# Will this change to a Trainium2 kernel pass its check?

The kernel runs 3 model parts in a row (stable3, qwenmoe, mobilellm) on the 8 cores of one Trainium2 chip. It is written with Tile and Bass and kept as a source tree under src/, which a build step joins into one file. The check builds it, runs it in the instruction-level simulator with the race detector on, and compares the outputs with a reference. The source before the change passes.

## The change

~~~diff
--- a/src/common/consts.py
+++ b/src/common/consts.py
@@ -1,15 +1,15 @@
 import numpy as np
 from concourse import bass
 from concourse.masks import make_identity
-from src.common.base import BF, CORES, F32, P, Buf
+from src.common.base import BF, CORES, F32, P, Bank, Buf
 EPS = 1e-06
 BUFFERS = [
     Buf("c.eye", (P,), BF, "setup", "end"),
     Buf("c.ones", (P,), BF, "setup", "end"),
     Buf("c.who", (4,), F32, "setup", "end"),
     Buf("c.eps", (1,), F32, "setup", "end"),
-    Buf("c.spare", (1,), F32, "setup", "end", 1),
 ]
+BANKS = [Bank("warm", 1, (512,))]
 def who_table():
     table = np.zeros((CORES, P, 4), np.float32)
     table[0::2, :, 0] = 1.0
@@ -22,10 +22,11 @@
     nc.vector.memset(cx.ones[:], 1.0)
     cx.eps = cx.arena.sb("c.eps")
     nc.vector.memset(cx.eps[:], EPS)
-    cx.spare = cx.arena.sb("c.spare")
+def identify(cx):
+    nc = cx.nc
+    cx.pool_id, cx.dve_id = nc.gpsimd.partition_id(), nc.vector.partition_id()
     cx.who = cx.arena.sb("c.who")
     table = nc.inline_tensor(who_table(), name="who_table")
-    cx.pid = nc.scalar.partition_id()
-    nc.scalar.dma_start(out=cx.who[:], in_=table[bass.ds(cx.pid, 1), :, :].rearrange("c p f -> (c p) f"))
+    nc.gpsimd.dma_start(out=cx.who[:], in_=table[bass.ds(cx.pool_id, 1), :, :].rearrange("c p f -> (c p) f"))
     cx.is_even = cx.who[:, 0:1]
 
--- a/src/common/tables.py
+++ b/src/common/tables.py
@@ -1,8 +1,5 @@
-from src.common.base import ACT
-def preload(cx, func):
-    cx.nc.scalar.activation(cx.spare[:], cx.eps[:1], func)
 def silu(cx):
-    preload(cx, ACT.Silu)
+    cx.nc.scalar.preload_act_table_set("silu_and_others")
 def log_exp(cx):
-    preload(cx, ACT.Ln)
+    cx.nc.scalar.preload_act_table_set("natural_log_exp_and_others")
 
--- /dev/null
+++ b/src/common/warm.py
@@ -0,0 +1,5 @@
+def warm(cx, count, columns=128):
+    bank = cx.arena.ps("warm")
+    for _ in range(count):
+        cx.nc.tensor.matmul(bank[:, :columns], cx.eye[:], cx.eye[:, :columns], start=True, stop=True)
+
--- a/src/mobilellm/mlp.py
+++ b/src/mobilellm/mlp.py
@@ -26,7 +26,8 @@
     bank = a.ps("m.down")
     for j in range(J):
         for m in range(M):
-            nc.tensor.matmul(bank[:, j], cx.stream["m.down"][:, m, j::J], cx.m_hid[:, m], start=m == 0, stop=m == M - 1)
+            w = cx.stream["m.down"][:, m, 128 * j : 128 * (j + 1)]
+            nc.tensor.matmul(bank[:, j], w, cx.m_hid[:, m], start=m == 0, stop=m == M - 1)
     cx.stream.retire("m.down")
     cx.m_part = a.sb("m.part")
     nc.vector.tensor_copy(cx.m_part[:], bank[:])
--- a/src/mobilellm/oproj.py
+++ b/src/mobilellm/oproj.py
@@ -6,7 +6,7 @@
     for j in range(J):
         for c in range(6):
             rows = 128 if c < 3 else 64
-            nc.tensor.matmul(bank[:, j], w[:rows, c, j::J], cx.m_mix[:rows, c], start=c == 0, stop=c == 5)
+            nc.tensor.matmul(bank[:, j], w[:rows, c, 128 * j : 128 * (j + 1)], cx.m_mix[:rows, c], start=c == 0, stop=c == 5)
     cx.stream.retire("m.wo")
     cx.x3_part = a.sb("x3.part")
     out = cx.x3_part[:].rearrange("p (j t) -> p j t", t=12)
--- a/src/mobilellm/output.py
+++ b/src/mobilellm/output.py
@@ -6,7 +6,7 @@
     nc = cx.nc
     cx.y2_own = cx.arena.sb("y2.own")
     flat = cx.x3[:].rearrange("p j t -> p (j t)")
-    nc.gpsimd.tensor_copy(cx.y2_own[:], flat[:, bass.ds(nc.gpsimd.partition_id() * 54, 54)])
+    nc.gpsimd.tensor_copy(cx.y2_own[:], flat[:, bass.ds(cx.pool_id * 54, 54)])
 def share(cx):
     part = cx.m_part[:].rearrange("p j t -> p (j t)").rearrange("p (S f) -> p S f", S=8)
     cx.y2_slots = cx.exchange.send("y2.slots", part)
@@ -18,7 +18,7 @@
     cx.y2 = cx.exchange.send("y2", mine[:])[:].rearrange("p S f -> p (S f)").rearrange("p (j t) -> p j t", j=J)
 def rows(cx):
     y = cx.arena.sb("m.y")
-    view = y[:].rearrange("t (p j) -> t j p", j=J)
+    view = y[:].rearrange("t (j p) -> t j p", p=128)
     def place(i, n, bank):
         (cx.nc.scalar.copy if i else cx.nc.vector.tensor_copy)(view[:, i : i + n], bank)
     to_rows(cx, ["m.out0", "m.out3"], [cx.y2[:, j] for j in range(J)], 5, place)
--- a/src/mobilellm/plan.py
+++ b/src/mobilellm/plan.py
@@ -3,24 +3,24 @@
 from src.common.stream import Load, pieces
 from src.mobilellm.config import COUPLES, D, E, G, HID, J, KV, M, Q, ROWS, S, T
 BUFFERS = [
-    Buf("m.g", (2, J), BF, "setup", "m.mlp"),
-    Buf("m.cs", (2, 32), BF, "setup", "prepare"),
+    Buf("m.grows", (128,), BF, "s.norm", "prepare", 2 * J),
+    Buf("m.g", (2, J), BF, "prepare", "m.mlp"),
+    Buf("m.cs", (2, 32), BF, "s.norm", "prepare"),
     Buf("m.rope", (2, 2, 128), BF, "prepare", "m.rotate"),
     Buf("m.roll", (3, 64), BF, "prepare", "prepare"),
     Buf("m.pick", (KV, ROWS), BF, "prepare", "m.newvals", 12),
     Buf("m.qblk", (COUPLES, ROWS), BF, "prepare", "m.scores"),
     Buf("m.kT", (COUPLES, S + 2), BF, "m.keys", "m.scores"),
     Buf("m.own", (J, 12), F32, "m.qkv", "m.oproj"),
-    Buf("m.xg", (J, 12), BF, "m.qkv", "m.newvals"),
-    Buf("m.sq", (J, 12), BF, "m.qkv", "m.newvals"),
-    Buf("m.r", (12,), F32, "m.qkv", "m.newvals"),
-    Buf("m.rcol", (1,), F32, "m.newvals", "m.newvals", 12),
-    Buf("m.qk", (7, 12), BF, "prepare", "m.rotate"),
+    Buf("m.xg", (J, 12), BF, "m.qkv", "m.qkv"),
+    Buf("m.sq", (J, 12), BF, "m.qkv", "m.qkv"),
+    Buf("m.r", (12,), F32, "m.qkv", "m.qkv"),
+    Buf("m.qkv", (9, 12), BF, "prepare", "m.newvals"),
     Buf("m.v", (KV * E,), BF, "m.newvals", "m.newvals", 12),
     Buf("m.vrows", (E,), BF, "m.newvals", "m.values", ROWS),
-    Buf("m.top", (4,), F32, "m.scores", "m.weights", ROWS),
-    Buf("m.exp", (S + 2,), F32, "m.scores", "m.weights", ROWS),
-    Buf("m.prob", (S + 2,), BF, "m.scores", "m.weights", ROWS),
+    Buf("m.top", (4,), F32, "m.softmax", "m.weights", ROWS),
+    Buf("m.exp", (S + 2,), F32, "m.softmax", "m.weights", ROWS),
+    Buf("m.prob", (S + 2,), BF, "m.softmax", "m.weights", ROWS),
     Buf("m.diag", (ROWS,), BF, "m.weights", "m.values", ROWS),
     Buf("m.pT", (2, ROWS), BF, "m.weights", "m.values", 96),
     Buf("m.mix", (6, 12), BF, "m.values", "m.oproj"),
@@ -45,9 +45,9 @@
     Bank("m.kT1", 1, (5, S), BF),
     Bank("m.kT2", 2, (5, S), BF),
     Bank("m.stats", 3, (12,)),
-    Bank("m.rcol", 4, (1,), F32, 12),
-    Bank("m.qk", 2, (7, 12)),
-    Bank("m.v", 5, (KV * E,), F32, 12),
+    Bank("m.gT", 6, (2 * J,), BF),
+    Bank("m.qkv", 2, (9, 12)),
+    Bank("m.v", 5, (KV * E,), BF, 12),
     Bank("m.newk", 1, (2, 12)),
     Bank("m.rope", 3, (6, 12)),
     Bank("m.vrows", 5, (E,), F32, ROWS),
@@ -64,7 +64,7 @@
     Bank("m.out3", 3, (8, 128), BF, T),
 ]
 def _rows(name):
-    return lambda ins: ins[f"mobilellm_{name}"][:, :].rearrange("(p j) f -> p j f", j=J)
+    return lambda ins: ins[f"mobilellm_{name}"][:, :].rearrange("(j p) f -> p j f", p=128)
 def _cache(name, half):
     def source(ins):
         past = ins[f"mobilellm_{name}_past"][6 * half : 6 * half + 6, :, :, :]
--- a/src/mobilellm/prepare.py
+++ b/src/mobilellm/prepare.py
@@ -2,11 +2,16 @@
 from src.mobilellm.config import COUPLES, E, J, KV, ROWS, S, SCALE
 def load(cx):
     nc, a = cx.nc, cx.arena
-    cx.m_g, cx.m_cs = a.sb("m.g"), a.sb("m.cs")
+    cx.m_grows, cx.m_cs = a.sb("m.grows"), a.sb("m.cs")
     for i, name in enumerate(("mobilellm_g_a", "mobilellm_g_m")):
-        nc.gpsimd.dma_start(out=cx.m_g[:, i], in_=cx.ins[name].rearrange("(p j) -> p j", j=J))
+        nc.gpsimd.dma_start(out=cx.m_grows[J * i : J * (i + 1)], in_=cx.ins[name].rearrange("(j p) -> j p", p=128))
     for i, name in enumerate(("mobilellm_cos", "mobilellm_sin")):
         nc.gpsimd.dma_start(out=cx.m_cs[:, i], in_=cx.ins[name][0:1, :].to_broadcast([128, 32]))
+def gains(cx):
+    bank = cx.arena.ps("m.gT")
+    cx.nc.tensor.transpose(bank[:], cx.m_grows[:], cx.eye[: 2 * J, : 2 * J])
+    cx.m_g = cx.arena.sb("m.g")
+    cx.nc.vector.tensor_copy(cx.m_g[:].rearrange("p i j -> p (i j)"), bank[:])
 def rope_matrix(cx):
     nc = cx.nc
     cx.m_rope = cx.arena.sb("m.rope")
@@ -31,9 +36,9 @@
     for kv in range(KV):
         out = cx.m_pick[:, kv].rearrange("b (c k g) -> b c k g", k=KV, g=3)[:, :, kv]
         nc.gpsimd.tensor_copy(out, cx.eye[:12, :12].unsqueeze(2).to_broadcast([12, 12, 3]))
-    cx.m_qblk, cx.m_qk = cx.arena.sb("m.qblk"), cx.arena.sb("m.qk")
+    cx.m_qblk, cx.m_qkv = cx.arena.sb("m.qblk"), cx.arena.sb("m.qkv")
     nc.gpsimd.memset(cx.m_qblk[:], 0.0)
-    nc.gpsimd.memset(cx.m_qk[64:, 5:7], 0.0)
+    nc.gpsimd.memset(cx.m_qkv[64:, 6:9], 0.0)
 def pair(c, half):
     return 3 * c + half if c < 12 else 3 * (c - 12) + 2 + 18 * half
 def keys(cx):
--- a/src/mobilellm/qkv.py
+++ b/src/mobilellm/qkv.py
@@ -1,5 +1,5 @@
 from src.common.base import ACT, ALU
-from src.common.norms import row_rms, rsqrt
+from src.common.norms import row_rms
 from src.common.views import strided
 from src.mobilellm.config import D, E, G, J, KV, ROWS, S
 def tokens(cx):
@@ -9,33 +9,31 @@
     nc.scalar.activation(cx.m_sq[:], cx.x2[:], ACT.Square)
     nc.scalar.copy(cx.m_own[:], cx.x2[:])
 def _weights(cx, m, j):
-    q, k = cx.stream["m.q"][:, j], cx.stream["m.k"][:, j]
-    if m < 4:
-        return q[:, 128 * m : 128 * (m + 1)]
-    return k[:, 0:128] if m == 4 else q[:, 512:576] if m == 5 else k[:, 128:192]
+    name, lo, hi = [*[("q", 128 * i, 128 * i + 128) for i in range(4)], ("k", 0, 128), ("v", 0, 128), ("q", 512, 576), ("k", 128, 192), ("v", 128, 192)][m]
+    return cx.stream[f"m.{name}"][:, j, lo:hi]
 def project(cx):
     nc, a = cx.nc, cx.arena
-    bank, cx.m_r = a.ps("m.qk"), a.sb("m.r")
-    for m in range(7):
-        rows = 128 if m < 5 else 64
+    bank, cx.m_r = a.ps("m.qkv"), a.sb("m.r")
+    for m in range(9):
+        rows = 128 if m < 6 else 64
         for j in range(J):
             nc.tensor.matmul(bank[:rows, m], _weights(cx, m, j), cx.m_xg[:, j], start=j == 0, stop=j == J - 1)
         if m == 0:
             row_rms(cx, cx.m_r[:], a.ps("m.stats")[:], cx.m_sq, J, D)
-    cx.stream.retire("m.q", "m.k")
-    for rows, span in ((128, slice(0, 5)), (64, slice(5, 7))):
+    cx.stream.retire("m.q", "m.k", "m.v")
+    for rows, span in ((128, slice(0, 6)), (64, slice(6, 9))):
         n = span.stop - span.start
         r = cx.m_r[:rows].unsqueeze(1).to_broadcast([rows, n, 12])
-        nc.vector.tensor_tensor(cx.m_qk[:rows, span], bank[:rows, span], r, ALU.mult)
+        nc.vector.tensor_tensor(cx.m_qkv[:rows, span], bank[:rows, span], r, ALU.mult)
 TURNS = [
     (slice(0, 2), 0, slice(0, 3, 2), 0, 0),
     (slice(0, 1), 1, slice(1, 2), 0, 0),
     (slice(1, 3), 1, slice(0, 3, 2), 1, 1),
     (slice(2, 3), 0, slice(1, 2), 1, 1),
-    (slice(3, 6, 2), 0, slice(3, 6, 2), 0, 1),
+    (slice(3, 7, 3), 0, slice(3, 6, 2), 0, 1),
     (slice(3, 4), 1, slice(4, 5), 0, 1),
 ]
-KEY_TURNS = [(slice(4, 5), 0, slice(0, 1), 0, 0), (slice(4, 5), 1, slice(0, 1), 1, 1), (slice(6, 7), 0, slice(1, 2), 0, 1)]
+KEY_TURNS = [(slice(4, 5), 0, slice(0, 1), 0, 0), (slice(4, 5), 1, slice(0, 1), 1, 1), (slice(7, 8), 0, slice(1, 2), 0, 1)]
 def rotate(cx):
     nc, a = cx.nc, cx.arena
     qbank, kbank = a.ps("m.rope"), a.ps("m.newk")
@@ -43,7 +41,7 @@
         for src, half, to, first, last in turns:
             out = slice(64 * first, 64 * last + 64)
             w = cx.m_rope[:, which, half, : out.stop - out.start]
-            nc.tensor.matmul(bank[out, to], w, cx.m_qk[:, src], start=True, stop=True)
+            nc.tensor.matmul(bank[out, to], w, cx.m_qkv[:, src], start=True, stop=True)
     flat, step = cx.m_qblk[:].rearrange("p c r -> p (c r)"), ROWS + KV * G
     nc.scalar.copy(cx.m_kT[:, 0:12, S], kbank[:, 0])
     for half in range(2):
@@ -56,15 +54,10 @@
             nc.vector.tensor_copy(strided(flat[p], base, [[step, n], [1, G]]), src.rearrange("p g b -> p b g"))
 def new_values(cx):
     nc, a = cx.nc, cx.arena
-    rbank, vbank = a.ps("m.rcol"), a.ps("m.v")
-    for j in range(J):
-        nc.tensor.matmul(rbank[:], cx.m_sq[:, j], cx.ones[:, 0:1], start=j == 0, stop=j == J - 1)
-    for j in range(J):
-        nc.tensor.matmul(vbank[:], cx.m_xg[:, j], cx.stream["m.v"][:, j], start=j == 0, stop=j == J - 1)
-    cx.stream.retire("m.v")
-    rcol, v = a.sb("m.rcol"), a.sb("m.v")
-    rsqrt(cx, rcol[:], rbank[:], 1.0 / D, cx.eps[:12])
-    nc.vector.tensor_scalar(v[:], vbank[:], rcol[:], None, ALU.mult)
+    vbank, v = a.ps("m.v"), a.sb("m.v")
+    nc.tensor.transpose(vbank[:, 0:128], cx.m_qkv[:, 5], cx.eye[:])
+    nc.tensor.transpose(vbank[:, 128:192], cx.m_qkv[:64, 8], cx.eye[:64, :64])
+    nc.scalar.copy(v[:], vbank[:])
     bank = a.ps("m.vrows")
     for kv in range(KV):
         nc.tensor.matmul(bank[:], cx.m_pick[:, kv], v[:, E * kv : E * (kv + 1)], start=kv == 0, stop=kv == KV - 1)
--- a/src/qwenmoe/down.py
+++ b/src/qwenmoe/down.py
@@ -1,9 +1,7 @@
 from src.common.evac import spread
 from src.common.matmul import accumulate
-from src.qwenmoe.config import A, EXPERTS, J, NEXT, NEXT_T, ROWS
+from src.qwenmoe.config import A, EXPERTS, J, NEXT_T, ROWS
 PLACES = [("q.y0", 0, 5), ("q.y1", 5, 4), ("q.y2", 9, 4), ("q.y3", 13, 3)]
-def _columns(w, j):
-    return w[:, j:NEXT:A] if j < A else w[:, NEXT + 128 * (j - A) : NEXT + 128 * (j - A + 1)]
 def _jobs(cx, e, c, blocks):
     rows = ROWS[c]
     w = cx.stream[f"q.down{e}{c}"][:rows]
@@ -11,7 +9,7 @@
         for j in range(first, first + n):
             if j in blocks:
                 out, first_of_bank = cx.q_banks[name][:, j - first], e == 0 and c == 0 and j == first
-                yield out, _columns(w, j), cx.q_hid[:rows, e, c], first_of_bank, e == EXPERTS - 1 and c == 2
+                yield out, w[:, 128 * j : 128 * (j + 1)], cx.q_hid[:rows, e, c], first_of_bank, e == EXPERTS - 1 and c == 2
 def down(cx):
     cx.q_banks = {name: cx.arena.ps(name) for name, _, _ in PLACES}
     for e in range(EXPERTS):
--- a/src/qwenmoe/norm.py
+++ b/src/qwenmoe/norm.py
@@ -15,7 +15,7 @@
         nc.tensor.matmul(bank[:, e], cx.q_gates[:, e : e + 1].to_broadcast([T, 128]), cx.eye[:T, :T], start=True, stop=True)
     cx.q_gatesB, cx.q_pick = a.sb("q.gatesB"), a.sb("q.pick")
     nc.vector.tensor_copy(cx.q_gatesB[:], bank[:])
-    nc.gpsimd.tensor_copy(cx.q_pick[:], cx.eye[:T, bass.ds(nc.gpsimd.partition_id() // 2 * 12, 12)])
+    nc.gpsimd.tensor_copy(cx.q_pick[:], cx.eye[:T, bass.ds(cx.pool_id // 2 * 12, 12)])
 def norm(cx):
     nc, a = cx.nc, cx.arena
     cx.q_xg, cx.q_sq = a.sb("q.xg"), a.sb("q.sq")
--- a/src/qwenmoe/output.py
+++ b/src/qwenmoe/output.py
@@ -1,14 +1,15 @@
 from src.common.base import ALU
 from src.common.exchange import fold
 from src.common.transpose import to_rows
-from src.qwenmoe.config import A, J, NEXT, T
+from src.qwenmoe.config import A, J
 def share(cx):
     cx.x2_slots = cx.exchange.send("x2", cx.x2_part[:])
 def take(cx):
     cx.x2 = bank = cx.arena.ps("x2.sum")
     fold(cx, bank[:], cx.x2_slots, last=False)
     for j in range(A):
-        cx.nc.tensor.matmul(bank[:, j], cx.y0[:, j:NEXT:A], cx.q_pick[:], start=False, stop=j == A - 1, skip_group_check=True)
+        block = cx.y0[:, 128 * j : 128 * (j + 1)]
+        cx.nc.tensor.matmul(bank[:, j], block, cx.q_pick[:], start=False, stop=j == A - 1, skip_group_check=True)
 def send_rest(cx):
     cx.y1_slots = cx.exchange.send("y1.slots", cx.q_part[:].rearrange("p (R j) t -> p R (j t)", R=8))
 def sum_rest(cx):
@@ -16,19 +17,12 @@
     bank, mine = a.ps("y1.sum"), a.sb("y1.mine")
     fold(cx, bank[:], cx.y1_slots)
     nc.vector.tensor_copy(mine[:], bank[:])
-    cx.y1 = cx.exchange.send("y1", mine[:])[:].rearrange("p R (j t) -> p (R j) t", t=T)
+    cx.y1 = cx.exchange.send("y1", mine[:])[:].rearrange("p R (j t) -> p (R j) t", j=2)
 def rows(cx):
-    cx.q_y = y = cx.arena.sb("q.y")
-    def view(tile, i, n):
-        if i < A:
-            return tile[:, :NEXT].rearrange("t (p j) -> t j p", j=A)[:, i : i + n]
-        return tile[:, NEXT + 128 * (i - A) : NEXT + 128 * (i - A + n)].rearrange("t (j p) -> t j p", p=128)
+    y = cx.arena.sb("q.y")
     def place(i, n, bank):
-        for lo, hi in ((i, min(i + n, A)), (max(i, A), i + n)):
-            if lo < hi:
-                part = bank[:, lo - i : hi - i]
-                cx.nc.vector.tensor_tensor(view(y, lo, hi - lo), part, view(cx.y0, lo, hi - lo), ALU.add)
+        out, x = (tile[:, 128 * i : 128 * (i + n)].rearrange("t (j p) -> t j p", p=128) for tile in (y, cx.y0))
+        cx.nc.vector.tensor_tensor(out, bank, x, ALU.add)
     to_rows(cx, ["q.out6", "q.out7"], [cx.y1[:, j] for j in range(J)], 8, place)
-def store(cx):
-    cx.nc.sync.dma_start(out=cx.outs[1][:, :], in_=cx.q_y[:])
+    cx.nc.sync.dma_start(out=cx.outs[1][:, :], in_=y[:])
 
--- a/src/qwenmoe/plan.py
+++ b/src/qwenmoe/plan.py
@@ -40,12 +40,12 @@
                 def source(ins, name=name, e=e, half=half):
                     w = ins[f"qwenmoe_w_{name}"][e] if e < ROUTED else ins[f"qwenmoe_w_s{name[0]}"][:, :]
                     return w.rearrange("(p j) f -> p j f", j=J)[:, HALF * half : HALF * (half + 1)]
-                yield Load(f"q.{name}{e}{half}", (HALF, F), pieces(128, HALF, 4, source))
+                yield Load(f"q.{name}{e}{half}", (HALF, F), pieces(128, HALF, 2, source))
 def down_loads():
     for e in range(EXPERTS):
         for c, rows in enumerate(ROWS):
             def source(ins, e=e, c=c, rows=rows):
                 w = ins["qwenmoe_w_down"][e] if e < ROUTED else ins["qwenmoe_w_sd"][:, :]
                 return w[128 * c : 128 * c + rows, :]
-            yield Load(f"q.down{e}{c}", (D,), pieces(rows, D, D // 2, source))
+            yield Load(f"q.down{e}{c}", (D,), pieces(rows, D, D, source))
 
--- a/src/schedule.py
+++ b/src/schedule.py
@@ -4,6 +4,7 @@
 from src.common.arena import Arena
 from src.common.exchange import Exchange
 from src.common.stream import Stream
+from src.common.warm import warm
 from src.mobilellm import attend as m_attend
 from src.mobilellm import mlp as m_mlp
 from src.mobilellm import oproj as m_oproj
@@ -39,12 +40,12 @@
     cx.exchange = Exchange(cx, cx.stack, ROUTES)
 ROUTES = [*s_plan.ROUTES, *q_plan.ROUTES, *m_plan.ROUTES]
 BUFFERS = [*consts.BUFFERS, *s_plan.BUFFERS, *q_plan.BUFFERS, *m_plan.BUFFERS, *(r.buffer() for r in ROUTES)]
-BANKS = [*s_plan.BANKS, *q_plan.BANKS, *m_plan.BANKS]
+BANKS = [*consts.BANKS, *s_plan.BANKS, *q_plan.BANKS, *m_plan.BANKS]
 SCHEDULE = (
-    ("setup", open_exchange, s_norm.load, consts.setup, q_norm.load, m_prepare.load, start_stream, tables.log_exp),
-    ("s.norm", s_norm.norm, tables.silu),
+    ("setup", tables.log_exp, open_exchange, s_norm.load, q_norm.load, consts.setup, start_stream, partial(warm, count=80)),
+    ("s.norm", s_norm.norm, tables.silu, m_prepare.load, consts.identify),
     ("s.gateup", s_gateup.gateup),
-    ("prepare", s_norm.residual, q_norm.prepare, m_prepare.rope_matrix, m_prepare.picks, tables.log_exp),
+    ("prepare", s_norm.residual, q_norm.prepare, m_prepare.gains, m_prepare.rope_matrix, m_prepare.picks, tables.log_exp),
     ("s.down", s_down.down),
     ("x1", s_output.share),
     ("q.norm", q_norm.norm, q_gateup.start, partial(q_gateup.matmuls, name="gate", e=0)),
@@ -52,18 +53,19 @@
     ("q.gateup0", partial(q_gateup.matmuls, name="up", e=0), partial(q_gateup.unit, e=0)),
     ("x1b", s_output.share_rest),
     ("q.gateup1", partial(q_gateup.expert, e=1)),
+    ("q.gateup2", partial(q_gateup.expert, e=2)),
     ("s.out", s_output.rows),
-    ("q.gateup2", partial(q_gateup.expert, e=2)),
     ("q.gateup3", partial(q_gateup.expert, e=3), tables.log_exp),
     ("q.down", q_down.down),
     ("x2", q_output.share),
+    ("q.keep", q_down.keep, q_output.send_rest),
     ("m.keys", m_prepare.keys),
-    ("q.keep", q_down.keep, q_output.send_rest),
     ("x2.take", q_output.take),
     ("m.qkv", m_qkv.tokens, m_qkv.project),
     ("m.rotate", m_qkv.rotate),
-    ("m.scores", m_attend.scores, m_attend.softmax_rows),
+    ("m.scores", m_attend.scores),
     ("m.newvals", m_qkv.new_values),
+    ("m.softmax", m_attend.softmax_rows),
     ("m.weights", m_attend.weights),
     ("m.values", m_attend.values),
     ("m.oproj", m_oproj.oproj),
@@ -72,7 +74,7 @@
     ("x3.take", m_oproj.take),
     ("m.mlp", m_mlp.norm, tables.silu, m_output.own, m_mlp.gateup, m_mlp.down),
     ("m.out", m_output.share),
-    ("y1.rows", q_output.rows, s_output.store, q_output.store),
+    ("y1.rows", s_output.rest_rows, q_output.rows),
     ("m.sum", m_output.total),
     ("m.rows", m_output.rows),
     ("end",),
--- a/src/stable3/norm.py
+++ b/src/stable3/norm.py
@@ -1,11 +1,12 @@
 from concourse import bass
 from src.common.base import ACT, ALU
 from src.common.norms import rsqrt
-from src.stable3.config import A, B, K, NEXT, T
+from src.stable3.config import A, B, D, K, NEXT, T
 def load(cx):
     nc, a = cx.nc, cx.arena
     cx.s_x = a.sb("s.x")
-    nc.sync.dma_start(out=cx.s_x[:], in_=cx.ins["stable3_x"][:, :])
+    for part in (slice(0, 1024), slice(1024, D)):
+        nc.sync.dma_start(out=cx.s_x[:, part], in_=cx.ins["stable3_x"][:, part])
     cx.s_gb = a.sb("s.gb")
     for i, name in enumerate(("stable3_g_m", "stable3_b_m")):
         nc.scalar.dma_start(out=cx.s_gb[:, i], in_=cx.ins[name].rearrange("(p k) -> p k", k=K))
@@ -36,7 +37,7 @@
     nc, a = cx.nc, cx.arena
     own, bank, rest = a.sb("s.own"), a.ps("s.ownT"), a.ps("s.restT")
     blocks = cx.s_x[:, :NEXT].rearrange("t (p j) -> t j p", j=A)
-    nc.gpsimd.tensor_copy(own[:], blocks[:, bass.ds(nc.gpsimd.partition_id() * 2, 2)])
+    nc.gpsimd.tensor_copy(own[:], blocks[:, bass.ds(cx.pool_id * 2, 2)])
     for j in range(B):
         nc.tensor.transpose(rest[:, j], cx.s_x[:, NEXT + 128 * j : NEXT + 128 * (j + 1)], cx.eye[:T, :T])
     for j in range(2):
--- a/src/stable3/output.py
+++ b/src/stable3/output.py
@@ -1,6 +1,5 @@
 from concourse import bass
 from src.common.exchange import fold
-from src.common.transpose import to_rows
 from src.stable3.config import A, B, NEXT, T
 def share(cx):
     nc, a = cx.nc, cx.arena
@@ -16,19 +15,21 @@
     nc, a = cx.nc, cx.arena
     bank, mine = a.ps("x1b.sum"), a.sb("x1b.mine")
     fold(cx, bank[:], cx.x1b_slots)
-    own = cx.s_restT[:, bass.ds(nc.vector.partition_id(), 1)].rearrange("p c t -> p (c t)")
+    own = cx.s_restT[:, bass.ds(cx.dve_id, 1)].rearrange("p c t -> p (c t)")
     nc.vector.tensor_add(mine[:], bank[:], own)
     cx.x1b = cx.exchange.send("x1b", mine[:])[:].rearrange("p (j h) t -> p j (h t)", h=2)
 def rows(cx):
-    cx.y0 = y = cx.arena.sb("s.y")
-    strided = y[:, :NEXT].rearrange("t (p j) -> t j p", j=A)
-    def place(i, n, bank):
-        if i < A:
-            (cx.nc.scalar.copy if i else cx.nc.vector.tensor_copy)(strided[:, i : i + n], bank)
-        else:
-            cx.nc.vector.tensor_copy(y[:, NEXT:].rearrange("t (j p) -> t j p", p=128), bank)
-    blocks = [cx.x1[:, j] for j in range(A)] + [cx.x1b[:, j] for j in range(B)]
-    to_rows(cx, ["s.out6", "s.out7"], blocks, 8, place)
-def store(cx):
+    nc = cx.nc
+    cx.y0 = cx.arena.sb("s.y")
+    for q in range(4):
+        bank = cx.arena.ps(f"s.rows{4 + q % 2}")
+        for j in range(A):
+            nc.tensor.matmul(bank[:, j::A], cx.x1[:, j], cx.eye[:, 32 * q : 32 * (q + 1)], start=True, stop=True)
+        (nc.scalar.copy if q % 2 else nc.vector.tensor_copy)(cx.y0[:, 512 * q : 512 * (q + 1)], bank[:])
+def rest_rows(cx):
+    bank = cx.arena.ps("s.rest")
+    for j in range(B):
+        cx.nc.tensor.transpose(bank[:, j], cx.x1b[:, j], cx.eye[:])
+    cx.nc.vector.tensor_copy(cx.y0[:, NEXT:].rearrange("t (j p) -> t j p", p=128), bank[:])
     cx.nc.sync.dma_start(out=cx.outs[0][:, :], in_=cx.y0[:])
 
--- a/src/stable3/plan.py
+++ b/src/stable3/plan.py
@@ -38,19 +38,20 @@
     Bank("s.yb", 0, (4, T)),
     Bank("x1.sum", 3, (192,)),
     Bank("x1b.sum", 3, (48,)),
-    Bank("s.out6", 6, (8, 128), BF, T),
-    Bank("s.out7", 7, (8, 128), BF, T),
+    Bank("s.rows4", 4, (512,), F32, T),
+    Bank("s.rows5", 5, (512,), F32, T),
+    Bank("s.rest", 7, (B, 128), BF, T),
 ]
 def gate_up_loads():
     for k in range(0, K, STEP):
         for name in ("gate", "up"):
             def source(ins, name=name, k=k):
                 return ins[f"stable3_w_{name}"][:, :].rearrange("(p k) f -> p k f", k=K)[:, k : k + STEP]
-            yield Load(f"s.{name}{k}", (STEP, F), pieces(128, STEP, 2, source))
+            yield Load(f"s.{name}{k}", (STEP, F), pieces(128, STEP, 1, source))
 def down_loads():
     for c in range(CHUNKS):
         rows = 128 if c < FULL else REST
         def source(ins, c=c, rows=rows):
             return ins["stable3_w_down"][128 * c : 128 * c + rows, :]
-        yield Load(f"s.down{c}", (D,), pieces(rows, D, D // 2, source))
+        yield Load(f"s.down{c}", (D,), pieces(rows, D, D, source))
 
~~~

## Review

No result has been printed yet, so the diff alone is known. It moves buffers between stages, adds PSUM banks and takes partition_id once on gpsimd and once on vector. This read opens src/common/arena.py: how does it place buffers and banks, and what does it check about sharing and lifetimes?

~~~text
$ cat -n src/common/arena.py | sed -n '1,38p'
1	from src.common.base import P
2	RING = 146 * 1024
3	TOTAL = 206 * 1024
4	BANK = 2048
5	def pack(buffers, stages):
6	    at = {s: i for i, s in enumerate(stages)}
7	    life = {b.name: (at[b.born], at[b.dies]) for b in buffers}
8	    placed, where = [], {}
9	    for b in sorted(buffers, key=lambda b: (life[b.name][0] - life[b.name][1], -b.bytes, b.name)):
10	        lo, hi = life[b.name]
11	        start = 0
12	        for off, size, first, last in sorted(placed):
13	            if first <= hi and lo <= last and off < start + b.bytes and start < off + size:
14	                start = off + size
15	        placed.append((start, b.bytes, lo, hi))
16	        where[b.name] = start
17	        assert RING + start + b.bytes <= TOTAL, f"SBUF plan: {b.name} ends at {RING + start + b.bytes}"
18	    return where
19	class Arena:
20	    def __init__(self, tc, stack, buffers, banks, stages):
21	        self.sbuf = stack.enter_context(tc.sbuf_pool(name="arena", bufs=1))
22	        self.psum = stack.enter_context(tc.psum_pool(name="banks", bufs=1))
23	        self.buffers = {b.name: b for b in buffers}
24	        self.banks = {b.name: b for b in banks}
25	        assert len(self.buffers) == len(buffers) and len(self.banks) == len(banks)
26	        self.where = pack(buffers, stages)
27	        self.made = 0
28	    def tag(self, name):
29	        self.made += 1
30	        return f"{name}_{self.made}".replace(".", "_")
31	    def sb(self, name):
32	        b = self.buffers[name]
33	        return self.sbuf.tile([b.parts, *b.shape], b.dtype, offset=RING + self.where[name], name=self.tag(name))
34	    def ring(self, name, shape, dtype, offset, parts=P):
35	        return self.sbuf.tile([parts, *shape], dtype, offset=offset, name=self.tag(name))
36	    def ps(self, name):
37	        b = self.banks[name]
38	        return self.psum.tile([b.parts, *b.shape], b.dtype, offset=b.bank * BANK, name=self.tag(name))
~~~

The arena packs by stage lifetime with no check that a tile is touched only within it. This read of src/stable3/plan.py asks which stages bound each stable3 buffer and which banks they occupy, since s.y, s.rows4, s.rows5 and s.rest are affected.

~~~text
$ cat -n src/stable3/plan.py | sed -n '1,55p'
1	from src.common.base import BF, F32, Bank, Buf
2	from src.common.exchange import Route
3	from src.common.stream import Load, pieces
4	from src.stable3.config import A, B, CHUNKS, D, F, FULL, K, REST, STEP, T
5	BUFFERS = [
6	    Buf("s.x", (D,), BF, "setup", "prepare", T),
7	    Buf("s.xn", (D,), BF, "s.norm", "s.norm", T),
8	    Buf("s.stats", (5, 6), F32, "s.norm", "s.norm", T),
9	    Buf("s.moments", (4,), F32, "s.norm", "s.norm", T),
10	    Buf("s.gb", (2, K), BF, "setup", "s.norm"),
11	    Buf("s.gbf", (2, K), F32, "s.norm", "s.norm"),
12	    Buf("s.own", (2, 128), BF, "prepare", "prepare", T),
13	    Buf("s.ownT", (2, T), BF, "prepare", "x1"),
14	    Buf("s.restT", (2 * B, T // 2), BF, "prepare", "x1b"),
15	    Buf("s.hT", (K, T), BF, "s.norm", "s.gateup"),
16	    Buf("s.tmp", (CHUNKS, T), F32, "s.gateup", "s.gateup"),
17	    Buf("s.hid", (CHUNKS, T), BF, "s.gateup", "s.down"),
18	    Buf("s.part", (A, T), BF, "s.down", "x1"),
19	    Buf("x1.mine", (192,), BF, "x1", "x1"),
20	    Buf("s.partb", (B, T), BF, "x1", "q.gateup0"),
21	    Buf("x1b.mine", (48,), BF, "x1b", "s.out"),
22	    Buf("s.y", (D,), BF, "s.out", "y1.rows", T),
23	]
24	ROUTES = [Route("x1.slots", "scatter", 192), Route("x1", "gather", 192), Route("x1b.slots", "scatter", 48), Route("x1b", "gather", 48)]
25	BANKS = [
26	    Bank("s.tr6", 6, (10, T), BF),
27	    Bank("s.tr7", 7, (10, T), BF),
28	    Bank("s.ownT", 4, (2, T), BF),
29	    Bank("s.restT", 5, (B, T), BF),
30	    Bank("s.gate0", 0, (4, T)),
31	    Bank("s.gate1", 1, (3, T)),
32	    Bank("s.up0", 2, (4, T)),
33	    Bank("s.up1", 3, (3, T)),
34	    Bank("s.y0", 4, (4, T)),
35	    Bank("s.y1", 5, (4, T)),
36	    Bank("s.y2", 6, (4, T)),
37	    Bank("s.y3", 7, (4, T)),
38	    Bank("s.yb", 0, (4, T)),
39	    Bank("x1.sum", 3, (192,)),
40	    Bank("x1b.sum", 3, (48,)),
41	    Bank("s.out6", 6, (8, 128), BF, T),
42	    Bank("s.out7", 7, (8, 128), BF, T),
43	]
44	def gate_up_loads():
45	    for k in range(0, K, STEP):
46	        for name in ("gate", "up"):
47	            def source(ins, name=name, k=k):
48	                return ins[f"stable3_w_{name}"][:, :].rearrange("(p k) f -> p k f", k=K)[:, k : k + STEP]
49	            yield Load(f"s.{name}{k}", (STEP, F), pieces(128, STEP, 2, source))
50	def down_loads():
51	    for c in range(CHUNKS):
52	        rows = 128 if c < FULL else REST
53	        def source(ins, c=c, rows=rows):
54	            return ins["stable3_w_down"][128 * c : 128 * c + rows, :]
55	        yield Load(f"s.down{c}", (D,), pieces(rows, D, D // 2, source))
~~~

This read of src/qwenmoe/plan.py asks which stages and banks the qwenmoe buffers hold, against which the moved y1 send and the q.y store must be set.

~~~text
$ cat -n src/qwenmoe/plan.py | sed -n '1,50p'
1	from src.common.base import BF, CORES, F32, Bank, Buf
2	from src.common.exchange import Route
3	from src.common.stream import Load, pieces
4	from src.qwenmoe.config import A, D, EXPERTS, F, J, ROUTED, ROWS, T
5	BUFFERS = [
6	    Buf("q.gates", (ROUTED,), BF, "setup", "prepare", T),
7	    Buf("q.g", (J,), BF, "setup", "q.norm"),
8	    Buf("q.gatesB", (ROUTED, T), F32, "prepare", "q.factors"),
9	    Buf("q.xg", (J, T), BF, "q.norm", "q.gateup3"),
10	    Buf("q.sq", (J, T), BF, "q.norm", "q.factors"),
11	    Buf("q.r", (EXPERTS, T), F32, "q.factors", "q.gateup3"),
12	    Buf("q.tmp0", (3, T), F32, "q.gateup0", "q.gateup3"),
13	    Buf("q.tmp1", (3, T), F32, "q.gateup0", "q.gateup3"),
14	    Buf("q.hid", (EXPERTS, 3, T), BF, "q.norm", "q.down"),
15	    Buf("q.pick", (12,), BF, "prepare", "x2", T),
16	    Buf("x2.part", (CORES, A * 12), BF, "q.down", "x2"),
17	    Buf("q.part", (J, T), BF, "q.keep", "y1.sum"),
18	    Buf("y1.mine", (192,), BF, "y1.sum", "y1.rows"),
19	    Buf("q.y", (D,), BF, "y1.rows", "end", T),
20	]
21	ROUTES = [Route("x2", "scatter", A * 12, alone=True), Route("y1.slots", "scatter", 192), Route("y1", "gather", 192)]
22	BANKS = [
23	    Bank("q.gatesB", 6, (ROUTED, T)),
24	    Bank("q.stats", 3, (T,)),
25	    *[Bank(f"q.gu{b}", b, (3, T)) for b in range(3)],
26	    Bank("q.y0", 4, (5, T)),
27	    Bank("q.y1", 5, (4, T)),
28	    Bank("q.y2", 6, (4, T)),
29	    Bank("q.y3", 7, (3, T)),
30	    Bank("x2.sum", 0, (A, 12)),
31	    Bank("y1.sum", 6, (192,)),
32	    Bank("q.out6", 6, (8, 128), BF, T),
33	    Bank("q.out7", 7, (8, 128), BF, T),
34	]
35	HALF = J // 2
36	def gate_up_loads():
37	    for e in range(EXPERTS):
38	        for name in ("gate", "up"):
39	            for half in range(2):
40	                def source(ins, name=name, e=e, half=half):
41	                    w = ins[f"qwenmoe_w_{name}"][e] if e < ROUTED else ins[f"qwenmoe_w_s{name[0]}"][:, :]
42	                    return w.rearrange("(p j) f -> p j f", j=J)[:, HALF * half : HALF * (half + 1)]
43	                yield Load(f"q.{name}{e}{half}", (HALF, F), pieces(128, HALF, 4, source))
44	def down_loads():
45	    for e in range(EXPERTS):
46	        for c, rows in enumerate(ROWS):
47	            def source(ins, e=e, c=c, rows=rows):
48	                w = ins["qwenmoe_w_down"][e] if e < ROUTED else ins["qwenmoe_w_sd"][:, :]
49	                return w[128 * c : 128 * c + rows, :]
50	            yield Load(f"q.down{e}{c}", (D,), pieces(rows, D, D // 2, source))
~~~

The plans show q.pick ending at stage x2, while the diff leaves q_output.take, in x2.take, reading cx.q_pick; m.qkv and m.softmax lifetimes also shift the packing. This read of src/common/base.py asks how Buf counts bytes, so that offsets can be worked out.

~~~text
$ cat -n src/common/base.py | sed -n '1,23p'
1	from concourse import mybir
2	BF = mybir.dt.bfloat16
3	F32 = mybir.dt.float32
4	ALU = mybir.AluOpType
5	ACT = mybir.ActivationFunctionType
6	AX = mybir.AxisListType
7	ENG = mybir.EngineType
8	P = 128
9	CORES = 8
10	GROUPS = [list(range(CORES))]
11	SIZE = {BF: 2, F32: 4}
12	class Buf:
13	    def __init__(self, name, shape, dtype, born, dies, parts=P):
14	        self.name, self.shape, self.dtype, self.born, self.dies, self.parts = name, tuple(shape), dtype, born, dies, parts
15	    @property
16	    def bytes(self):
17	        n = SIZE[self.dtype]
18	        for d in self.shape:
19	            n *= d
20	        return -(-n // 32) * 32
21	class Bank:
22	    def __init__(self, name, bank, shape, dtype=F32, parts=P):
23	        self.name, self.bank, self.shape, self.dtype, self.parts = name, bank, tuple(shape), dtype, parts
~~~

The file src/common/base.py rounds each buffer to 32 bytes. Shapes use J, D, F, T and similar names. This grep asks what numbers those names hold in the config files.

~~~text
$ grep -rnE '^[A-Z_, ]+ = ' src
src/qwenmoe/down.py:4:PLACES = [("q.y0", 0, 5), ("q.y1", 5, 4), ("q.y2", 9, 4), ("q.y3", 13, 3)]
src/qwenmoe/config.py:1:T, D, EPS = 96, 2048, 1e-06
src/qwenmoe/config.py:2:J = D // 128
src/qwenmoe/config.py:3:ROUTED, F = 3, 704 // 2
src/qwenmoe/config.py:4:EXPERTS = ROUTED + 1
src/qwenmoe/config.py:5:ROWS = [128, 128, 96]
src/qwenmoe/config.py:6:NEXT_T, NEXT = 48, 1152
src/qwenmoe/config.py:7:A = NEXT // 128
src/qwenmoe/config.py:8:B = J - A
src/qwenmoe/config.py:9:ALL, PAIR = ("core_a", "core_b", "hbm"), ("core_a", "core_b")
src/qwenmoe/config.py:10:SPEC = {
src/qwenmoe/plan.py:5:BUFFERS = [
src/qwenmoe/plan.py:21:ROUTES = [Route("x2", "scatter", A * 12, alone=True), Route("y1.slots", "scatter", 192), Route("y1", "gather", 192)]
src/qwenmoe/plan.py:22:BANKS = [
src/qwenmoe/plan.py:35:HALF = J // 2
src/stable3/config.py:1:T, D, EPS = 96, 2560, 1e-06
src/stable3/config.py:2:K = D // 128
src/stable3/config.py:3:F = 6912 // 8
src/stable3/config.py:4:FULL, REST = divmod(F, 128)
src/stable3/config.py:5:CHUNKS = FULL + 1
src/stable3/config.py:6:ROWS = [128] * FULL + [REST]
src/stable3/config.py:7:NEXT = 2048
src/stable3/config.py:8:A, B = NEXT // 128, (D - NEXT) // 128
src/stable3/config.py:9:STEP = 4
src/stable3/config.py:10:ALL = ("core_a", "core_b", "hbm")
src/stable3/config.py:11:SPEC = {
src/stable3/plan.py:5:BUFFERS = [
src/stable3/plan.py:24:ROUTES = [Route("x1.slots", "scatter", 192), Route("x1", "gather", 192), Route("x1b.slots", "scatter", 48), Route("x1b", "gather", 48)]
src/stable3/plan.py:25:BANKS = [
src/mobilellm/config.py:1:T, D, EPS = 48, 1152, 1e-06
src/mobilellm/config.py:2:J = D // 128
src/mobilellm/config.py:3:B, KV, G, E, S = 12, 3, 3, 64, 192
src/mobilellm/config.py:4:ROWS = B * KV * G
src/mobilellm/config.py:5:COUPLES = 18
src/mobilellm/config.py:6:Q = KV * G * E
src/mobilellm/config.py:7:HID = 3072 // 8
src/mobilellm/config.py:8:M = HID // 128
src/mobilellm/config.py:9:SCALE = 0.125
src/mobilellm/config.py:10:ALL, PAIR = ("core_a", "core_b", "hbm"), ("core_a", "core_b")
src/mobilellm/config.py:11:SPEC = {
(70 lines in all)
~~~

Sizes and lifetimes put q.pick (stages 3 to 15) and q.part (16 to 28) both at the first byte after m.rope, yet take reads q.pick later, in x2.take. This read asks on which engines keys runs and how it uses the banks m.kT1 and m.kT2, which now follow q.keep.

~~~text
$ cat -n src/mobilellm/prepare.py | sed -n '1,55p'
1	from src.common.base import ALU
2	from src.mobilellm.config import COUPLES, E, J, KV, ROWS, S, SCALE
3	def load(cx):
4	    nc, a = cx.nc, cx.arena
5	    cx.m_g, cx.m_cs = a.sb("m.g"), a.sb("m.cs")
6	    for i, name in enumerate(("mobilellm_g_a", "mobilellm_g_m")):
7	        nc.gpsimd.dma_start(out=cx.m_g[:, i], in_=cx.ins[name].rearrange("(p j) -> p j", j=J))
8	    for i, name in enumerate(("mobilellm_cos", "mobilellm_sin")):
9	        nc.gpsimd.dma_start(out=cx.m_cs[:, i], in_=cx.ins[name][0:1, :].to_broadcast([128, 32]))
10	def rope_matrix(cx):
11	    nc = cx.nc
12	    cx.m_rope = cx.arena.sb("m.rope")
13	    roll = cx.arena.sb("m.roll")
14	    eye, one, turned = roll[:, 0], roll[:, 1], roll[:, 2]
15	    nc.vector.tensor_tensor(eye, cx.eye[:, :64], cx.eye[:, 64:], ALU.add)
16	    for lo in (0, 32):
17	        to, back = slice(lo, lo + 32), slice(32 - lo, 64 - lo)
18	        nc.vector.tensor_tensor(one[:, to], eye[:, to], cx.m_cs[:, 0], ALU.mult)
19	        nc.vector.tensor_tensor(turned[:, to], eye[:, back], cx.m_cs[:, 1], ALU.mult)
20	        nc.vector.tensor_tensor(one[:, to], one[:, to], turned[:, to], ALU.add if lo else ALU.subtract)
21	    nc.gpsimd.memset(cx.m_rope[:], 0.0)
22	    for which, factor in ((0, SCALE), (1, 1.0)):
23	        for half in range(2):
24	            p = slice(64 * half, 64 * half + 64)
25	            out = cx.m_rope[p, which, half].rearrange("k (d m) -> k d m", d=2)
26	            nc.vector.tensor_scalar(out, one[p].unsqueeze(1).to_broadcast([64, 2, 64]), factor, None, ALU.mult)
27	def picks(cx):
28	    nc = cx.nc
29	    cx.m_pick = cx.arena.sb("m.pick")
30	    nc.gpsimd.memset(cx.m_pick[:], 0.0)
31	    for kv in range(KV):
32	        out = cx.m_pick[:, kv].rearrange("b (c k g) -> b c k g", k=KV, g=3)[:, :, kv]
33	        nc.gpsimd.tensor_copy(out, cx.eye[:12, :12].unsqueeze(2).to_broadcast([12, 12, 3]))
34	    cx.m_qblk, cx.m_qk = cx.arena.sb("m.qblk"), cx.arena.sb("m.qk")
35	    nc.gpsimd.memset(cx.m_qblk[:], 0.0)
36	    nc.gpsimd.memset(cx.m_qk[64:, 5:7], 0.0)
37	def pair(c, half):
38	    return 3 * c + half if c < 12 else 3 * (c - 12) + 2 + 18 * half
39	def keys(cx):
40	    nc, a = cx.nc, cx.arena
41	    cx.m_kT = a.sb("m.kT")
42	    raws = [cx.stream[f"m.keys{h}"][:96] for h in range(2)]
43	    order = [*range(6), *range(6, 18)]
44	    for turn, c0 in enumerate(range(0, COUPLES, 3)):
45	        group = order[c0 : c0 + 3]
46	        bank = a.ps(f"m.kT{1 + turn % 2}")
47	        for n, c in enumerate(group):
48	            for half in range(2):
49	                block = pair(c, half)
50	                for i in range(2):
51	                    out = bank[64 * half : 64 * half + 64, n, 96 * i : 96 * (i + 1)]
52	                    nc.tensor.transpose(out, raws[block // 18][:, block % 18, E * i : E * (i + 1)], cx.eye[:96, :96])
53	        copy = nc.scalar.copy if turn % 2 else nc.vector.tensor_copy
54	        copy(cx.m_kT[:, group[0] : group[0] + 3, :S], bank[:, :3])
55	    cx.stream.retire("m.keys0", "m.keys1")
~~~

keys alternates banks 1 and 2 with copies on vector and scalar. The end of src/schedule.py is not shown in the diff. This read asks whether run fixes the instruction order, for example by a manual schedule, and how stages are passed to the arena.

~~~text
$ cat -n src/schedule.py | sed -n '80,87p'
80	def run(tc, ins, outs):
81	    cx = Context(tc, ins, outs)
82	    with ExitStack() as cx.stack:
83	        cx.arena = Arena(tc, cx.stack, BUFFERS, BANKS, [stage for stage, *_ in SCHEDULE])
84	        cx.stack.enter_context(tc.manual_schedule())
85	        for _, *parts in SCHEDULE:
86	            for part in parts:
87	                part(cx)
~~~

run enters a manual schedule. Arena tiles are created with an explicit offset, so an overlap falls to Tile. This grep asks which pages under docs explain pool.tile with an offset and the manual schedule.

~~~text
$ grep -rnE 'pool\.tile\(.*offset|manual_schedule|block_collective|placed tile|offset=N|wait_inc|tile_critical\(' docs
(library or docs, not printed)
~~~

docs/trainium-docs/programming-models/02-tile.md line 48 covers placed tiles and line 184 the manual schedule. This read asks what a first write over older tiles waits for, and whether later reads of the older tile count.

~~~text
$ cat -n docs/trainium-docs/programming-models/02-tile.md | sed -n '46,76p'
(library or docs, not printed)
~~~

Line 184 of docs/trainium-docs/programming-models/02-tile.md is on the manual schedule. This read asks what that section says of a written order that cannot be met.

~~~text
$ cat -n docs/trainium-docs/programming-models/02-tile.md | sed -n '182,206p'
(library or docs, not printed)
~~~

By the page, the first write to a tile placed by offset is held back until earlier-written tiles on those bytes are no longer used; in a manual schedule a waiting instruction delays the later ones of its ordered engine; and where nothing but a later instruction of its own engine would free the slot that an instruction needs, the compile ends in a deadlock. src/qwenmoe/down.py imports spread from src/common/evac.py. This read asks which engines spread uses, for the q.part writes of q.keep.

~~~text
$ cat -n src/common/evac.py | sed -n '1,6p'
1	def spread(cx, jobs):
2	    for i, (out, bank) in enumerate(jobs):
3	        if i % 2:
4	            cx.nc.scalar.copy(out, bank)
5	        else:
6	            cx.nc.vector.tensor_copy(out, bank)
~~~

The same rule needs the other side, the last use of q.pick. An earlier build error would also change the outcome, so names that the diff removes or renames matter. This grep asks where q_pick, q_part, pid, spare, is_even and m_qk are used over the whole of src.

~~~text
$ grep -rnE 'q_pick|cx\.pid|cx\.spare|is_even|m_qk\b|q_part|cx\.q_y\b|cx\.who' src
src/qwenmoe/down.py:36:    cx.q_part = cx.arena.sb("q.part")
src/qwenmoe/down.py:37:    spread(cx, [(cx.q_part[:, first : first + n], cx.q_banks[name][:]) for name, first, n in PLACES])
src/qwenmoe/norm.py:16:    cx.q_gatesB, cx.q_pick = a.sb("q.gatesB"), a.sb("q.pick")
src/qwenmoe/norm.py:18:    nc.gpsimd.tensor_copy(cx.q_pick[:], cx.eye[:T, bass.ds(nc.gpsimd.partition_id() // 2 * 12, 12)])
src/qwenmoe/output.py:11:        cx.nc.tensor.matmul(bank[:, j], cx.y0[:, j:NEXT:A], cx.q_pick[:], start=False, stop=j == A - 1, skip_group_check=True)
src/qwenmoe/output.py:13:    cx.y1_slots = cx.exchange.send("y1.slots", cx.q_part[:].rearrange("p (R j) t -> p R (j t)", R=8))
src/qwenmoe/output.py:21:    cx.q_y = y = cx.arena.sb("q.y")
src/qwenmoe/output.py:33:    cx.nc.sync.dma_start(out=cx.outs[1][:, :], in_=cx.q_y[:])
src/mobilellm/prepare.py:34:    cx.m_qblk, cx.m_qk = cx.arena.sb("m.qblk"), cx.arena.sb("m.qk")
src/mobilellm/prepare.py:36:    nc.gpsimd.memset(cx.m_qk[64:, 5:7], 0.0)
src/mobilellm/qkv.py:29:        nc.vector.tensor_tensor(cx.m_qk[:rows, span], bank[:rows, span], r, ALU.mult)
src/mobilellm/qkv.py:46:            nc.tensor.matmul(bank[out, to], w, cx.m_qk[:, src], start=True, stop=True)
src/mobilellm/oproj.py:13:    nc.vector.scalar_tensor_tensor(out, cx.m_own[:], cx.is_even, bank[:], ALU.mult, ALU.add)
src/common/tables.py:3:    cx.nc.scalar.activation(cx.spare[:], cx.eps[:1], func)
src/common/consts.py:25:    cx.spare = cx.arena.sb("c.spare")
src/common/consts.py:26:    cx.who = cx.arena.sb("c.who")
src/common/consts.py:28:    cx.pid = nc.scalar.partition_id()
src/common/consts.py:29:    nc.scalar.dma_start(out=cx.who[:], in_=table[bass.ds(cx.pid, 1), :, :].rearrange("c p f -> (c p) f"))
src/common/consts.py:30:    cx.is_even = cx.who[:, 0:1]
~~~

q.part is written on vector and scalar, while q.pick is last read by tensor in take, behind all transposes of keys. The open question for the check is whether the new order of q.keep, m.keys and x2.take can run.

## Verdict

1. The change swaps stages so that q.keep precedes m.keys; x2.take still follows both. src/schedule.py line 84 fixes the written order on each engine.
2. q.pick ends at x2 in src/qwenmoe/plan.py line 15, yet take reads it (output.py line 11). In the changed plan, relative to the end of the setup-to-end buffers, m.g 64 + s.y 5120 + m.pick 672 + m.qkv 224 + m.qblk 3904 + m.rope 1024 = 11008. Both q.part (stages 16 to 28) and q.pick (3 to 15) start there.
3. Before, they shared a start too: 64 + 5120 + 672 + 3904 + 1024 + 192 = 10976. Tile made keep wait for take, but keys stood ahead of keep, so tensor reached take.
4. Now the vector and scalar copies of keep (evac.py lines 4 and 6) wait for take's tensor matmuls and stand ahead of the copies in keys (prepare.py lines 53 and 54). The third transpose group reuses bank 1 and needs the first vector copy. Tensor stops there, ahead of take: a cycle.
5. Removed names spare and pid are replaced or unused elsewhere. The packing of other buffers, the remaining bank reuse and the exchange order were not worked through and stay open, weighed below the cycle, which the build likely reports first.

Forecast: deadlock.

## The check

~~~text
tile_stack_stable3_qwenmoe_mobilellm.py: 36 modules, 1099 lines
E   concourse.bass_interp.DeadlockException: Deadlock detected!
E   Tile q_part_144_1917 (needed by I-1919, InstTensorCopy from src/common/evac.py:4) is waiting for a slot of tag 'offset=180096 bytes=3072 bufs=1 align_bytes=32' of pool 'arena' (bufs=1); live tiles on the bytes of that tag's free slots: q_pick_79_860.
E   Tile m_kT1_148_1953 (needed by I-1954, InstMatmult from src/mobilellm/prepare.py:57) is waiting for a slot of tag 'offset=2048 bytes=2048 bufs=1 align_bytes=32' of pool 'banks' (bufs=1); all of that tag's slots are held by m_kT1_146_1925.
E   If the tiles on a line above must be live at the same time, raise bufs= for their tag or give some of them another tag.
E   If tiles on the same bytes must be live at the same time, give one of them other bytes, for example with offset= or a larger ring window.
Core 0 deadlocked waiting for tile slot q_part_144_1917 (space=SB, bytes=393216, tag=Some("offset=180096 bytes=3072 bufs=1 align_bytes=32_arena_95")) in I-1919
Core 0 deadlocked waiting for tile slot q_part_144_1917 (space=SB, bytes=393216, tag=Some("offset=180096 bytes=3072 bufs=1 align_bytes=32_arena_95")) in I-1918
Core 0 deadlocked waiting for tile slot m_kT1_148_1953 (space=PSUM, bytes=262144, tag=Some("offset=2048 bytes=2048 bufs=1 align_bytes=32_banks_98")) in I-1954
(cores stuck: [0]; every core's waits and its program are in check.log)
1 failed
~~~

## Finding the cause

The check answered with a deadlock: q_part_144_1917 waits for q_pick_79_860, and m_kT1_148_1953 waits behind it. Before a patch, this grep asks for each place where an arena buffer is taken, to compare the stages of use with the planned lifetimes.

~~~text
$ grep -rnE '\.sb\("|a\.ps\(|arena\.ps\(' src
src/qwenmoe/down.py:14:    cx.q_banks = {name: cx.arena.ps(name) for name, _, _ in PLACES}
src/qwenmoe/down.py:25:    part = cx.arena.sb("x2.part")
src/qwenmoe/down.py:34:    cx.q_part = cx.arena.sb("q.part")
src/qwenmoe/gateup.py:6:    cx.q_hid, cx.q_turn, cx.q_gu = cx.arena.sb("q.hid"), 0, {}
src/qwenmoe/gateup.py:8:    bank = cx.q_gu[name] = cx.arena.ps(f"q.gu{cx.q_turn % 3}")
src/qwenmoe/norm.py:7:    cx.q_g = a.sb("q.g")
src/qwenmoe/norm.py:9:    cx.q_gates = a.sb("q.gates")
src/qwenmoe/norm.py:13:    bank = a.ps("q.gatesB")
src/qwenmoe/norm.py:16:    cx.q_gatesB, cx.q_pick = a.sb("q.gatesB"), a.sb("q.pick")
src/qwenmoe/norm.py:21:    cx.q_xg, cx.q_sq = a.sb("q.xg"), a.sb("q.sq")
src/qwenmoe/norm.py:28:    cx.q_r = r = a.sb("q.r")
src/qwenmoe/norm.py:29:    row_rms(cx, r[:, ROUTED], a.ps("q.stats")[:], cx.q_sq, J, D)
src/qwenmoe/output.py:8:    cx.x2 = bank = cx.arena.ps("x2.sum")
src/qwenmoe/output.py:17:    bank, mine = a.ps("y1.sum"), a.sb("y1.mine")
src/qwenmoe/output.py:22:    y = cx.arena.sb("q.y")
src/stable3/down.py:15:    banks, rest = [a.ps(f"s.y{i}") for i in range(4)], [a.ps("s.yb")]
src/stable3/down.py:20:    cx.s_part = a.sb("s.part")
src/stable3/gateup.py:6:    banks = {name: (a.ps(f"s.{name}0"), a.ps(f"s.{name}1")) for name in ("gate", "up")}
src/stable3/gateup.py:16:    tmp, hid = a.sb("s.tmp"), a.sb("s.hid")
src/stable3/norm.py:7:    cx.s_x = a.sb("s.x")
src/stable3/norm.py:10:    cx.s_gb = a.sb("s.gb")
src/stable3/norm.py:15:    x, xn = cx.s_x, a.sb("s.xn")
src/stable3/norm.py:16:    stats, mv = a.sb("s.stats"), a.sb("s.moments")
src/stable3/norm.py:22:    gb = a.sb("s.gbf")
src/stable3/norm.py:24:    hT = a.sb("s.hT")
src/stable3/norm.py:26:        bank = a.ps(f"s.tr{6 + half}")
src/stable3/norm.py:38:    own, bank, rest = a.sb("s.own"), a.ps("s.ownT"), a.ps("s.restT")
src/stable3/norm.py:45:    cx.s_ownT, cx.s_restT = a.sb("s.ownT"), a.sb("s.restT")
src/stable3/output.py:7:    bank, mine = a.ps("x1.sum"), a.sb("x1.mine")
src/stable3/output.py:11:    partb = a.sb("s.partb")
src/stable3/output.py:16:    bank, mine = a.ps("x1b.sum"), a.sb("x1b.mine")
src/stable3/output.py:23:    cx.y0 = cx.arena.sb("s.y")
src/stable3/output.py:25:        bank = cx.arena.ps(f"s.rows{4 + q % 2}")
src/stable3/output.py:30:    bank = cx.arena.ps("s.rest")
src/mobilellm/output.py:7:    cx.y2_own = cx.arena.sb("y2.own")
src/mobilellm/output.py:15:    bank, mine = a.ps("y2.sum"), a.sb("y2.mine")
src/mobilellm/output.py:20:    y = cx.arena.sb("m.y")
src/mobilellm/mlp.py:7:    cx.m_xg3, cx.m_sq3, cx.m_r3 = a.sb("m.xg3"), a.sb("m.sq3"), a.sb("m.r3")
src/mobilellm/mlp.py:10:    row_rms(cx, cx.m_r3[:], a.ps("m.stats3")[:], cx.m_sq3, J, D)
src/mobilellm/mlp.py:12:    bank = cx.arena.ps(f"m.{name}")
(73 lines in all)
~~~

The check named the two waits of the cycle. The stages m.scores and m.softmax were split by the same change, so this read of src/mobilellm/attend.py asks which buffers scores and softmax_rows touch, to see whether a second lifetime is too short.

~~~text
$ cat -n src/mobilellm/attend.py | sed -n '1,41p'
1	from src.common.softmax import softmax
2	from src.common.base import ALU
3	from src.mobilellm.config import B, COUPLES, E, KV, ROWS, S
4	def scores(cx):
5	    bank = cx.arena.ps("m.scores")
6	    for c in range(COUPLES):
7	        cx.nc.tensor.matmul(bank[:, : S + 1], cx.m_qblk[:, c], cx.m_kT[:, c, : S + 1], start=c == 0, stop=c == COUPLES - 1)
8	    cx.m_scores = bank
9	def softmax_rows(cx):
10	    a = cx.arena
11	    cx.m_prob, cx.m_exp, cx.m_top = a.sb("m.prob"), a.sb("m.exp"), a.sb("m.top")
12	    softmax(cx, cx.m_prob[:, : S + 1], cx.m_exp[:, : S + 1], cx.m_scores[:, : S + 1], cx.m_top)
13	def weights(cx):
14	    nc, a = cx.nc, cx.arena
15	    diag, pT, bank = a.sb("m.diag"), a.sb("m.pT"), a.ps("m.pT")
16	    for i in range(2):
17	        nc.tensor.transpose(bank[:, i], cx.m_prob[:, 96 * i : 96 * (i + 1)], cx.eye[:ROWS, :ROWS])
18	    nc.vector.tensor_scalar(diag[:], cx.eye[:ROWS, :ROWS], cx.m_exp[:, S : S + 1], cx.m_top[:, 2:3], ALU.mult, ALU.mult)
19	    nc.vector.tensor_copy(pT[:], bank[:])
20	    cx.m_diag, cx.m_pT = diag, pT
21	def values(cx):
22	    nc, a = cx.nc, cx.arena
23	    bank, pT = a.ps("m.mix"), cx.m_pT
24	    raws = [cx.stream[f"m.vals{h}"][:96] for h in range(2)]
25	    for half in range(2):
26	        out = slice(64 * half, 64 * half + 64)
27	        nc.tensor.matmul(bank[out], cx.m_vrows[:], cx.m_diag[:], start=True, stop=False, skip_group_check=True)
28	    for b in range(B):
29	        for kv in range(KV):
30	            out = bank[64:] if kv == 1 else bank[:64]
31	            rows, block = slice(9 * b + 3 * kv, 9 * b + 3 * kv + 3), 3 * b + kv
32	            for i in range(2):
33	                w = raws[block // 18][:, block % 18, E * i : E * (i + 1)]
34	                nc.tensor.matmul(out[:, rows], w, pT[:, i, rows], start=False, stop=b == B - 1 and i == 1, skip_group_check=True)
35	    cx.stream.retire("m.vals0", "m.vals1")
36	    mix = a.sb("m.mix")
37	    view = bank[:].rearrange("p (b r) -> p r b", r=9)
38	    nc.vector.tensor_copy(mix[:64, 0:3], view[:64, 0:3])
39	    nc.vector.tensor_copy(mix[64:, 0:3], view[64:, 3:6])
40	    nc.vector.tensor_copy(mix[:64, 3:6], view[:64, 6:9])
41	    cx.m_mix = mix
~~~

The cycle rests on q.pick ending too early. This read of src/qwenmoe/plan.py as it now stands asks whether line 15 still ends q.pick at stage x2.

~~~text
$ cat -n src/qwenmoe/plan.py | sed -n '5,22p'
5	BUFFERS = [
6	    Buf("q.gates", (ROUTED,), BF, "setup", "prepare", T),
7	    Buf("q.g", (J,), BF, "setup", "q.norm"),
8	    Buf("q.gatesB", (ROUTED, T), F32, "prepare", "q.factors"),
9	    Buf("q.xg", (J, T), BF, "q.norm", "q.gateup3"),
10	    Buf("q.sq", (J, T), BF, "q.norm", "q.factors"),
11	    Buf("q.r", (EXPERTS, T), F32, "q.factors", "q.gateup3"),
12	    Buf("q.tmp0", (3, T), F32, "q.gateup0", "q.gateup3"),
13	    Buf("q.tmp1", (3, T), F32, "q.gateup0", "q.gateup3"),
14	    Buf("q.hid", (EXPERTS, 3, T), BF, "q.norm", "q.down"),
15	    Buf("q.pick", (12,), BF, "prepare", "x2", T),
16	    Buf("x2.part", (CORES, A * 12), BF, "q.down", "x2"),
17	    Buf("q.part", (J, T), BF, "q.keep", "y1.sum"),
18	    Buf("y1.mine", (192,), BF, "y1.sum", "y1.rows"),
19	    Buf("q.y", (D,), BF, "y1.rows", "end", T),
20	]
21	ROUTES = [Route("x2", "scatter", A * 12, alone=True), Route("y1.slots", "scatter", 192), Route("y1", "gather", 192)]
22	BANKS = [
~~~

The plan still ends q.pick at x2 on line 15, while src/mobilellm/attend.py showed scores and softmax_rows within the planned lifetimes of their buffers. The patch gives q.pick the lifetime up to x2.take. The question for the run is whether the kernel then builds and matches the reference.

The message names q_part_144_1917, which waits for the bytes held by q_pick_79_860, and m_kT1_148_1953, which waits for m_kT1_146_1925. src/qwenmoe/plan.py line 15 ends q.pick at stage x2, so the arena places q.part on its bytes, although take in src/qwenmoe/output.py reads q.pick later, in x2.take. The change moved q.keep ahead of m.keys in src/schedule.py. In the written order the vector and scalar copies of keep now wait for take, and the copies of keys stand behind them. The tensor transpose at src/mobilellm/prepare.py line 57 waits for bank 1, which the first of those vector copies must free, so tensor never reaches take. With m.keys ahead of q.keep the same overlap was harmless.

~~~diff
--- a/src/qwenmoe/plan.py
+++ b/src/qwenmoe/plan.py
@@ -12,7 +12,7 @@
     Buf("q.tmp0", (3, T), F32, "q.gateup0", "q.gateup3"),
     Buf("q.tmp1", (3, T), F32, "q.gateup0", "q.gateup3"),
     Buf("q.hid", (EXPERTS, 3, T), BF, "q.norm", "q.down"),
-    Buf("q.pick", (12,), BF, "prepare", "x2", T),
+    Buf("q.pick", (12,), BF, "prepare", "x2.take", T),
     Buf("x2.part", (CORES, A * 12), BF, "q.down", "x2"),
     Buf("q.part", (J, T), BF, "q.keep", "y1.sum"),
     Buf("y1.mine", (192,), BF, "y1.sum", "y1.rows"),
~~~

The kernel likely passes. q.pick then lives from stage 3 to stage 18 and is placed at 11008 before q.part, which moves to 11040, so keep no longer waits for take and the new stage order can run.

~~~text
tile_stack_stable3_qwenmoe_mobilellm.py: 36 modules, 1099 lines
Relative error of output 0 in the simulator: 3.004e-03
Relative error of output 1 in the simulator: 4.558e-03
Relative error of output 2 in the simulator: 5.898e-03
1 passed
~~~

## Why

In src/qwenmoe/plan.py q.pick ended at stage x2, although take in src/qwenmoe/output.py reads it in x2.take, so the arena placed q.part on its bytes. The change put q.keep ahead of m.keys in src/schedule.py. In the manual schedule the vector and scalar copies of keep then waited for take's tensor matmuls, the copies of keys stood behind them, and the third transpose group of keys, ahead of take, waited for bank 1, held until the first vector copy of keys. The build stopped, naming q_part_144_1917 against q_pick_79_860 and m_kT1_148_1953 against m_kT1_146_1925. With q.pick planned through x2.take and the new order kept, the check passed.

With q.pick and q.part on shared bytes, m.keys before q.keep passed and q.keep before m.keys deadlocked; with q.pick planned through x2.take, q.keep before m.keys passed.

Read before the verdict: src/common/arena.py:1-38, src/stable3/plan.py:1-55, src/qwenmoe/plan.py:1-50, src/common/base.py:1-23, src/mobilellm/prepare.py:1-55, src/schedule.py:80-87, docs/trainium-docs/programming-models/02-tile.md:46-76, docs/trainium-docs/programming-models/02-tile.md:182-206, src/common/evac.py:1-6.
